# Will this change to a Trainium2 kernel pass its check?

The kernel runs 3 model parts in a row (bertl, olmo1, exaone) on the 8 cores of one Trainium2 chip. It is written with Tile and Bass and kept as a source tree under src/, which a build step joins into one file. The check builds it, runs it in the instruction-level simulator with the race detector on, and compares the outputs with a reference. The source before the change passes.

## The change

~~~diff
--- a/src/schedule.py
+++ b/src/schedule.py
@@ -44,7 +44,6 @@
         o_tables.columns(k)
         b_out.spread(k, ("g_a", "b_a"))
         b_out.residual(k)
-        e_loads.past(k, "k", 0, 2, gate=(k.pe[0], 1))
         bridge(k, 5, 8)
         b_out.add(k, "A")
         b_out.norm(k, "A", A)
@@ -58,8 +57,8 @@
     o_fold.run(k, "q")
     bridge(k, 3, 6)
     o_loads.projections(k, "kv", gate=(k.pe[1], 1))
-    e_loads.past(k, "k", 2, 3)
-    with meeting(k, [*got["A"], *got["B"], t["o_ng"]], sems=4) as m:
+    e_loads.past(k, "k", 0, 3)
+    with meeting(k, [*got["A"], t["o_ng"]], sems=3) as m:
         b_ffn.up(k, "A")
         for i in (0, 2):
             b_ffn.down(k, "A", i, i + 2)
@@ -73,8 +72,7 @@
         o_enter.norm(k)
         b_ffn.down(k, "B", 1, 2)
         o_enter.flip(k)
-        gather(m, 3, t["o_ng"][:], t["o_nt"][:])
-        scatter(m, 2, got["B"], out["B"])
+        gather(m, 2, t["o_ng"][:], t["o_nt"][:])
     o_fold.run(k, "v")
     o_tables.run(k)
     o_enter.residual(k)
@@ -82,29 +80,29 @@
 def olmo1(k):
     t = k.t
     o_loads.gain(k)
-    o_loads.hidden(k, "g", range(6), gate=(k.pe[3], 1))
+    o_loads.hidden(k, "g", range(8), gate=(k.pe[3], 1))
     out, got = ({n: [t[f"o_{x}{n}{h}"] for h in range(2)] for n in "AB"} for x in "sg")
     late = {i: o_attend.Late(k, i) for i in (2, 3)}
-    with meeting(k, [*got["A"], *got["B"], t["o_hgA"]], sems=3) as m:
+    share, late_share = ([t[f"b_{x}{p}"] for p in pieces("B")] for x in "sg")
+    with meeting(k, [*got["A"], *got["B"], t["o_hgA"], *late_share], sems=4) as m:
+        scatter(m, 3, late_share, share)
         o_attend.first(k)
         o_out.project(k, "A")
         scatter(m, 0, got["A"], out["A"])
         o_attend.rest(k)
-        e_keys.run(k, 0, 2)
-        o_attend.second(k)
-        e_keys.run(k, 2, 4)
-        late[2].score()
         o_out.spread(k)
-        o_loads.hidden(k, "g", (6, 7), gate=(k.pe[1], 1))
+        e_keys.run(k, 0, 4)
         o_out.add(k, "A")
         o_out.norm(k, "A")
         o_out.flip(k, "A")
         gather(m, 2, t["o_hgA"][:], t["o_htA"][:])
+        o_attend.second(k)
+        b_close.run(k, "B")
+        late[2].score()
+        e_keys.run(k, 4, 6)
         late[2].turn()
-        b_close.run(k, "B")
-        e_keys.run(k, 4, 6)
+        e_keys.run(k, 6, 8)
         late[2].mix()
-        e_keys.run(k, 6, 8)
         late[3].score()
         o_loads.hidden(k, "u", range(8), gate=(k.pe[0], 1))
         o_loads.down(k, 2, 8)
@@ -116,21 +114,22 @@
         o_out.project(k, "B")
         scatter(m, 1, got["B"], out["B"])
     y0 = {n: k.nc.dram_tensor(f"y0{n}", [8, 128, g.width], BF) for n, g in GROUPS}
-    o_ffn.gates(k, 3, 7)
+    o_ffn.gates(k, 3, 8)
     e_attend.clear(k)
+    o_ffn.ups(k, 0, 2)
     o_out.add(k, "B")
     o_loads.down(k, 0, 2)
     e_loads.queries(k)
     e_loads.past(k, "v", 0, 4)
     with meeting(k, [t["o_hgB"], *y0.values()]) as m:
-        o_ffn.gates(k, 7, 8)
+        o_ffn.ups(k, 2, 3)
         o_out.norm(k, "B")
-        o_ffn.ups(k, 0, 2)
+        o_ffn.ups(k, 3, 5)
         o_out.flip(k, "B")
         gather(m, 0, t["o_hgB"][:], t["o_htB"][:])
         for i, n in enumerate("AB"):
             gather(m, 1 + i, y0[n][:, :, :], t[f"b_y0{n}"][:])
-        o_ffn.ups(k, 2, 8)
+        o_ffn.ups(k, 5, 8)
     store_y0(k, y0)
 def shares_of(k, name):
     return ([[k.t[f"o_d{x}{name}{h}{i}"] for h in range(2)] for i in range(3)] for x in "sg")
@@ -182,30 +181,31 @@
     e_out.add_norm(k, "a", True)
     o_ffn.gate_up(k, "B", 13, 14)
     e_out.flip(k)
-    o_ffn.gate_up(k, "B", 14, 15)
+    o_ffn.gate_up(k, "B", 14, 16)
     e_ffn.run(k)
-    o_ffn.gate_up(k, "B", 15, 16)
     send, recv = shares_of(k, "B")
     with meeting(k, [*sum(recv, []), t["e_parts1"], t["o_allA"], *(t[f"o_allB{i}"] for i in range(3))], sems=8) as m:
+        o_ffn.down(k, "B", 0)
+        scatter(m, 0, recv[0], send[0])
+        send_rows(k, m, 4)
+        store_rows(k, "A")
+        o_ffn.down(k, "B", 1)
+        scatter(m, 1, recv[1], send[1])
         e_out.partial(k, "m", [f"e_wd{i}" for i in range(4)], "e_hid")
         gather_rows(m, 3, t["e_parts1"][:], t["e_part"][:])
-        send_rows(k, m, 4)
-        store_rows(k, "A")
-        o_ffn.down(k, "B", 0)
-        scatter(m, 0, recv[0], send[0])
-        e_out.total(k, "m", "e_parts1")
-        o_ffn.down(k, "B", 1)
-        scatter(m, 1, recv[1], send[1])
-        e_out.add_norm(k, "m", False)
         o_close.run(k, "B", (0,))
+        send_rows(k, m, 5, 0)
+        store_rows(k, "B", 0)
         o_ffn.down(k, "B", 2)
         scatter(m, 2, recv[2], send[2])
+        o_close.run(k, "B", (1,))
+        send_rows(k, m, 6, 1)
+        store_rows(k, "B", 1)
+        e_out.total(k, "m", "e_parts1")
+        e_out.add_norm(k, "m", False)
+        o_close.run(k, "B", (2,))
+        send_rows(k, m, 7, 2)
         for q in range(4):
             k.stores.put(k.outs[2][:, q * 512 : q * 512 + 512], t["e_xb"][32 * q : 32 * q + 16, :])
-        send_rows(k, m, 5, 0)
-        store_rows(k, "B", 0)
-        for i in (1, 2):
-            o_close.run(k, "B", (i,))
-            send_rows(k, m, 5 + i, i)
-            store_rows(k, "B", i)
+        store_rows(k, "B", 2)
 
~~~

## Review

The diff reorders calls inside the meetings of olmo1 and moves the B scatter of the first stage into a meeting with four semaphores. Which files does the source tree hold, and how long is it?

~~~text
$ wc -l src/*
    1 src/NAME
  149 src/bertl/attend.py
   20 src/bertl/close.py
   11 src/bertl/config.py
   28 src/bertl/ffn.py
   25 src/bertl/flip.py
   26 src/bertl/loads.py
   47 src/bertl/out.py
   37 src/bertl/plan.py
  206 src/build.py
   23 src/common/arena.py
   10 src/common/base.py
   48 src/common/consts.py
   20 src/common/exchange.py
    5 src/common/first.py
   31 src/common/order.py
   54 src/common/rows.py
   30 src/common/shares.py
   65 src/common/softmax.py
   33 src/common/stream.py
   17 src/common/vectors.py
   12 src/common/warm.py
  108 src/exaone/attend.py
    5 src/exaone/config.py
   22 src/exaone/ffn.py
   22 src/exaone/keys.py
   30 src/exaone/loads.py
   64 src/exaone/out.py
   24 src/exaone/plan.py
   70 src/exaone/qkv.py
   22 src/main.py
  159 src/olmo1/attend.py
   21 src/olmo1/close.py
    5 src/olmo1/config.py
   29 src/olmo1/enter.py
   74 src/olmo1/ffn.py
   15 src/olmo1/fold.py
   22 src/olmo1/loads.py
   41 src/olmo1/out.py
   43 src/olmo1/plan.py
   30 src/olmo1/qkv.py
   23 src/olmo1/tables.py
  210 src/schedule.py
 1937 total
~~~

The list shows src/schedule.py with 210 lines and separate files per model. From the hunks at lines 44 to 136 of src/schedule.py, this read asks what stands around the moved calls of bertl, and in what order they ran before the change.

~~~text
$ cat -n src/schedule.py | sed -n '1,80p'
1	from src.bertl import attend as b_attend, close as b_close, ffn as b_ffn, flip as b_flip, loads as b_loads, out as b_out
2	from src.bertl import plan as b_plan
3	from src.bertl.config import A, B, GROUPS, pieces
4	from src.common import consts
5	from src.common.base import BF
6	from src.common.exchange import gather, gather_rows, meeting, scatter
7	from src.common.first import Stores
8	from src.common.warm import bridge
9	from src.exaone import attend as e_attend, ffn as e_ffn, keys as e_keys, loads as e_loads, out as e_out
10	from src.exaone import plan as e_plan, qkv as e_qkv
11	from src.olmo1 import attend as o_attend, close as o_close, enter as o_enter, ffn as o_ffn, fold as o_fold, loads as o_loads, out as o_out
12	from src.olmo1 import plan as o_plan, qkv as o_qkv, tables as o_tables
13	from src.olmo1.config import PARTS
14	LIFE = ["start", "b_flip", "b_qkv", "b_attend", "b_out", "b_up", "b_down", "b_close", "o_enter", "o_qkv", "o_attend", "o_out", "e_keys"]
15	LIFE += ["o_ffnA", "o_closeA", "e_qkv", "e_attend", "e_flip", "e_mix", "e_out", "e_norm", "e_ffn", "e_close", "o_upB", "o_downB", "o_closeB", "end"]
16	def place(k, arena):
17	    for table in (consts.table("start", "end"), b_plan.table(), o_plan.table(), e_plan.table()):
18	        arena.place(table, LIFE)
19	def run(k):
20	    bertl(k)
21	    olmo1(k)
22	    group_b(k)
23	def bertl(k):
24	    t = k.t
25	    b_loads.first(k)
26	    k.stores = Stores(k)
27	    consts.make(k.nc, t)
28	    b_loads.vectors(k)
29	    o_loads.first(k)
30	    e_loads.first(k)
31	    e_qkv.tables(k)
32	    b_loads.hidden(k, gate=(k.pe[2], 3))
33	    b_loads.own(k)
34	    o_loads.projections(k, "q")
35	    bridge(k, 7, 14)
36	    b_flip.run(k)
37	    out, got = ({n: [t[f"b_{x}{p}"] for p in pieces(n)] for n in "AB"} for x in "sg")
38	    with meeting(k, [*got["A"], *got["B"], t["b_xgA"], t["b_xgB"]], sems=4) as m:
39	        b_attend.run(k)
40	        b_out.project(k, "A")
41	        scatter(m, 0, got["A"], out["A"])
42	        b_out.project(k, "B")
43	        scatter(m, 1, got["B"], out["B"])
44	        o_tables.columns(k)
45	        b_out.spread(k, ("g_a", "b_a"))
46	        b_out.residual(k)
47	        e_loads.past(k, "k", 0, 2, gate=(k.pe[0], 1))
48	        bridge(k, 5, 8)
49	        b_out.add(k, "A")
50	        b_out.norm(k, "A", A)
51	        b_out.add(k, "B")
52	        b_out.flip(k, "A", A)
53	        gather(m, 2, t["b_xgA"][:], t["b_x1tA"][:])
54	        b_out.norm(k, "B", B)
55	        b_out.flip(k, "B", B)
56	        gather(m, 3, t["b_xgB"][:], t["b_x1tB"][:])
57	    b_out.spread(k, ("g_m", "b_m"))
58	    o_fold.run(k, "q")
59	    bridge(k, 3, 6)
60	    o_loads.projections(k, "kv", gate=(k.pe[1], 1))
61	    e_loads.past(k, "k", 2, 3)
62	    with meeting(k, [*got["A"], *got["B"], t["o_ng"]], sems=4) as m:
63	        b_ffn.up(k, "A")
64	        for i in (0, 2):
65	            b_ffn.down(k, "A", i, i + 2)
66	            scatter(m, i // 2, got["A"][i : i + 2], out["A"][i : i + 2])
67	        b_ffn.up(k, "B")
68	        o_fold.run(k, "k")
69	        o_loads.output(k, gate=(k.pe[3], 1))
70	        e_loads.past(k, "k", 3, 4)
71	        b_close.run(k, "A")
72	        b_ffn.down(k, "B", 0, 1)
73	        o_enter.norm(k)
74	        b_ffn.down(k, "B", 1, 2)
75	        o_enter.flip(k)
76	        gather(m, 3, t["o_ng"][:], t["o_nt"][:])
77	        scatter(m, 2, got["B"], out["B"])
78	    o_fold.run(k, "v")
79	    o_tables.run(k)
80	    o_enter.residual(k)
~~~

The same list names src/olmo1/attend.py, which by its name holds the first, rest, second and Late calls; of these the olmo1 hunk moves second and late[2].score from before o_out.spread and o_out.add to after them. What do o_out.spread and o_out.add write and read?

~~~text
$ grep -rnE '.*' src/olmo1/out.py
1:from src.common import rows, shares, vectors
2:from src.common.order import after, end
3:from src.olmo1.config import EPS, G
4:BANKS = {"A": (0, 1, 2, 5), "B": (6, 4, 7, 5)}
5:def project(k, name):
6:    t, jobs, mix = k.t, [], k.t[f"o_mixT{'AB'.index(name)}"]
7:    for h in range(2):
8:        xs = [mix[:, i, h * 128 : h * 128 + 128] for i in range(2)]
9:        jobs += [(t[f"o_s{name}{h}"], slice(c, c + 512), xs, [t["o_wo"][:, i, c : c + 512] for i in range(2)]) for c in range(0, 2048, 512)]
10:    banks = [k.bank[i] for i in ((0, 1, 2, 4) if name == "A" else (3, 4, 5, 7))]
11:    shares.make(k, f"o_project{name}", jobs, (mix, t["o_wo"]), banks)
12:def add(k, name):
13:    nc, t, made = k.nc, k.t, k.pe[1]
14:    bank, got = k.bank[BANKS[name][0]], [t[f"o_g{name}{h}"] for h in range(2)]
15:    with k.section(f"o_add{name}") as ends:
16:        nc.tensor.matmul(bank[:], t["ident"][:], t[f"o_yd{name}"][:], start=True, stop=False, skip_group_check=True)
17:        made.up(shares.add(k, bank, G.tok, range(4), G.width, got, begun=True)[1])
18:        end(ends, made, bank, t["ident"], t["sel16"], t[f"o_yd{name}"], *got)
19:def spread(k):
20:    vectors.spread(k, "o_spread", [(k.t["o_gm"], k.t["o_vec"], k.t["o_vec"][:], G.parts)], (7,))
21:def norm(k, name):
22:    nc, t = k.nc, k.t
23:    ve, kept = k.ve[3], k.ac[3]
24:    bank, sbank = (k.bank[i] for i in BANKS[name][:2])
25:    x1, h2, tmp = (t[f"o_{n}{name}"] for n in ("x1", "h2", "st"))
26:    with k.section(f"o_norm{name}") as ends:
27:        mean, rstd = rows.stats(k, bank[:], G, tmp[:], sbank, EPS)
28:        rows.apply(k, h2[:], bank[:], mean, rstd, t["o_gm"][:], None, t["o_u"][:])
29:        after(nc.scalar, ve)
30:        kept.up(nc.scalar.copy(x1[:], bank[:]))
31:        end(ends, ve, h2, tmp, sbank, t["o_u"], t["o_gm"], t["eps6"])
32:        end(ends, kept, x1, bank)
33:        end(ends, k.pe[3], t["mean4"])
34:        end(ends, k.po[2], t["half"])
35:def flip(k, name):
36:    t, ve = k.t, k.ve[3]
37:    flips, out = [k.bank[i] for i in BANKS[name][2:]], t[f"o_ht{name}"]
38:    with k.section(f"o_flip{name}") as ends:
39:        rows.flip(k, out, t[f"o_h2{name}"][:], flips, 512, step=4)
40:        end(ends, ve, out, *flips)
(41 lines in all)
~~~

src/olmo1/out.py lines 4 to 40 answer for the A half: add uses bank 0, norm also bank 1, flip banks 2 and 5, and project banks 0, 1, 2, 4. The lines of src/schedule.py show the old place of the scatter of B. Hazards to decide: banks held from o_attend.rest to second, key load gating, semaphores, and got B memory. Does src/olmo1/attend.py keep a bank live across the moved calls?

~~~text
$ cat -n src/olmo1/attend.py | sed -n '82,159p'
82	        end(ends, made, t["o_ng"], *(t[f"o_raw{n}"] for n in "qkv"), t["swap"], bank[3])
83	        end(ends, mixed, t["o_qk0"], t["o_qk1"], t["o_v"], t["o_p"], t["o_pT"], t["o_inv"], t["ident"], t["causal"])
84	        end(ends, soft.exped, *bank[0:2], t["o_sm"])
85	        end(ends, soft.copied, bank[4])
86	        end(ends, soft.recip, t["o_sm"])
87	        end(ends, kept, bank[2])
88	        end(ends, turned, t["o_rope"], t["o_cst"])
89	        end(ends, scaled, t["o_mixT0"], t["o_r"], bank[6])
90	def rest(k):
91	    t, made = k.t, k.pe[3]
92	    with k.section("o_rest") as ends:
93	        made.up(qkv.project(k, 1, 1, k.bank[5]))
94	        for v in range(2):
95	            ins = qkv.values(k, 1, v, k.bank[7])
96	        made.up(ins)
97	        end(ends, made, t["o_ng"], *(t[f"o_raw{n}"] for n in "qkv"), k.bank[5], k.bank[7])
98	def second(k):
99	    nc, t, bank = k.nc, k.t, k.bank
100	    made, raw, turned = k.pe[3], k.ac[3], k.ve[4]
101	    with k.section("o_second") as ends:
102	        for h in range(2):
103	            qkv.keep(k, bank[3 + 2 * h], h, raw)
104	            after(nc.tensor, raw)
105	            made.up(qkv.swap(k, bank[3 + 2 * h], h))
106	        raw.up(nc.scalar.copy(t["o_v"][:, 2:4, :], bank[7][:].rearrange("p (t c) -> p t c", t=2)))
107	        for h in range(2):
108	            nc.vector.wait_ge(raw.sem, 2 + 2 * h)
109	            if h:
110	                after(nc.vector, turned)
111	            qkv.turn(k, 1, h, bank[3 + 2 * h], h, turned, (made.sem, 1 + h))
112	        end(ends, made, t["swap"])
113	        end(ends, raw, t["o_v"], bank[7])
114	        end(ends, turned, t["o_rope"], t["o_cst"], t["o_qk0"], t["o_qk1"], bank[3], bank[5])
115	class Late:
116	    def __init__(self, k, i):
117	        self.k, self.i = k, i
118	        self.a, self.b, self.to = ((3, 5, 4), (3, 5, 7))[i - 2]
119	        scores = [k.bank[j][:, 0 : (i + 1) * P].unsqueeze(1) for j in (self.a, self.b)]
120	        self.soft = Softmax(k, lambda u: (i + 1) * P, lambda u: scores, [k.bank[self.to]], k.t["o_p"], k.t["o_sm"], k.t["o_inv"][:, i - 2 : i - 1, :])
121	        self.po, self.ro = (k.bank[j][:].rearrange("p (h c) -> p h c", h=2) for j in (6, 2))
122	    def score(self):
123	        k, t, soft = self.k, self.k.t, self.soft
124	        with k.section(f"o_score{self.i}") as ends:
125	            score(k, soft, 0, self.i)
126	            soft.best(0)
127	            soft.expo(0)
128	            soft.inverse(0)
129	            end(ends, soft.scored, t["o_qk0"], t["o_qk1"], t["ident"], t["causal"])
130	            end(ends, soft.exped, k.bank[self.a], k.bank[self.b], t["o_p"], t["o_sm"])
131	            end(ends, soft.recip, t["o_sm"], t["o_inv"])
132	    def turn(self):
133	        k, t, soft = self.k, self.k.t, self.soft
134	        with k.section(f"o_turn{self.i}") as ends:
135	            soft.turn(0, wait=False)
136	            copy(k, soft, 0, self.i)
137	            end(ends, soft.flipped, t["o_p"], t["ident"])
138	            end(ends, soft.copied, t["o_pT"], k.bank[self.to])
139	    def mix(self):
140	        k, t, nc = self.k, self.k.t, self.k.nc
141	        mixed, kept, scaled = k.pe[2], k.ac[1], k.ve[3]
142	        last = self.i == 3
143	        with k.section(f"o_mix{self.i}") as ends:
144	            if last:
145	                for h in range(2):
146	                    for u in range(2):
147	                        ins = nc.tensor.matmul(self.ro[:, h, u * P : (u + 1) * P], t["o_inv"][:, u, h : h + 1].to_broadcast([P, P]), t["ident"][:], start=True, stop=True, skip_group_check=True)
148	                mixed.up(ins)
149	                nc.scalar.wait_ge(mixed.sem, 1)
150	                kept.up(nc.scalar.copy(t["o_r"][:], self.ro))
151	                end(ends, kept, k.bank[2])
152	                end(ends, mixed, t["o_inv"], t["ident"])
153	            mix(k, None, 0, self.i, self.po, mixed)
154	            end(ends, mixed, t["o_v"], t["o_pT"], k.bank[6])
155	            if last:
156	                nc.vector.wait_ge(kept.sem, 1)
157	                nc.vector.wait_ge(mixed.sem, 2)
158	                scale(k, 1, self.po, scaled)
159	                end(ends, scaled, t["o_mixT1"], t["o_r"], k.bank[6])
~~~

The lines show that o_rest at lines 93 to 95 writes banks 5 and 7 and second reads both at lines 103 to 111, while o_out.spread names bank 7 and flip A bank 5. The diff now puts spread and flip between them. Which lines of src/common order the accesses and define a section?

~~~text
$ grep -rnE '.*' src/common/order.py
1:from contextlib import contextmanager
2:class Count:
3:    def __init__(self, tc, name):
4:        self.sem, self.n, self.past = tc.alloc_semaphore(name), 0, 0
5:    def up(self, ins, by=1):
6:        ins.then_inc(self.sem, by)
7:        self.n += by
8:        return self.n
9:class Kit:
10:    def __init__(self, tc, ins, outs):
11:        self.tc, self.nc, self.ins, self.outs = tc, tc.nc, ins, outs
12:        for name, n in (("pe", 4), ("ac", 4), ("ve", 5), ("po", 3)):
13:            setattr(self, name, [Count(tc, f"{name}{i}") for i in range(n)])
14:        self.counts = [*self.pe, *self.ac, *self.ve, *self.po]
15:        self.t = {}
16:    @contextmanager
17:    def section(self, name):
18:        for c in self.counts:
19:            c.past, c.n = c.past + c.n, 0
20:        ends, done = [], {}
21:        with self.tc.tile_critical(name=name, done=done):
22:            yield ends
23:            for c in self.counts:
24:                if c.n:
25:                    done[c.sem, c.n] = []
26:            for c, n, tensors in ends:
27:                done.setdefault((c.sem, n), []).extend(x[:] for x in tensors)
28:def end(ends, count, *tensors, at=None):
29:    ends.append((count, count.n if at is None else at, tensors))
30:def after(engine, count):
31:    engine.wait_ge(count.sem, count.n)
~~~

The same import line of src/olmo1/out.py names vectors as the module that o_out.spread calls with the tuple (7,). Does spread there write k.bank at that index, and what does it write and then read?

~~~text
$ grep -rnE '.*' src/common/vectors.py
1:from src.common.order import end
2:SEL = {2: "sel2", 4: "sel4"}
3:def add(k, bank, rows, parts, width):
4:    return k.nc.tensor.matmul(bank[:, 0:width], k.t[SEL[parts]][:], rows, start=False, stop=False, skip_group_check=True)
5:def spread(k, name, jobs, banks):
6:    nc, made, done = k.nc, k.pe[2], k.ac[2]
7:    with k.section(name) as ends:
8:        for i, (dst, src, rows, parts) in enumerate(jobs):
9:            bank, width = k.bank[banks[i % len(banks)]], dst.shape[1]
10:            if i >= len(banks):
11:                nc.tensor.wait_ge(done.sem, i - len(banks) + 1)
12:            made.up(nc.tensor.matmul(bank[:, 0:width], k.t[SEL[parts]][:], rows, start=True, stop=True))
13:            nc.scalar.wait_ge(made.sem, i + 1)
14:            done.up(nc.scalar.copy(dst[:], bank[:, 0:width]))
15:            end(ends, done, dst)
16:            end(ends, made, src, k.t[SEL[parts]])
17:        end(ends, done, *(k.bank[b] for b in banks[: len(jobs)]))
~~~

Line 15 of src/olmo1/out.py opens k.section, and lines 14 and 37 index k.bank. Where are section and bank defined, and are the banks fixed tiles?

~~~text
$ grep -rnE 'def section|\.section =|k\.bank =|self\.bank|bank = |class Kernel|tile_critical' src
src/olmo1/tables.py:13:        bank = k.bank[1][:].bitcast(BF)
src/olmo1/attend.py:27:    nc, t, bank = k.nc, k.t, k.bank
src/olmo1/attend.py:99:    nc, t, bank = k.nc, k.t, k.bank
src/olmo1/out.py:24:    bank, sbank = (k.bank[i] for i in BANKS[name][:2])
src/bertl/flip.py:14:            bank = k.bank[i][:].bitcast(BF)
src/bertl/close.py:7:    bank, sbank = (k.bank[i] for i in ((0, 1) if name == "A" else (3, 4)))
src/bertl/attend.py:18:    nc, t, bank = k.nc, k.t, k.bank
src/bertl/out.py:32:    bank, sbank = (k.bank[i] for i in BANKS[name][:2])
src/common/arena.py:9:        k.bank = [nc.alloc_psum_tensor(f"bank{i}", [P, 512], F32) for i in range(8)]
src/common/shares.py:11:            bank = banks[n % len(banks)]
src/common/stream.py:22:            with self.k.tc.tile_critical(name=f"{name}{i}", done=done):
src/common/order.py:17:    def section(self, name):
src/common/order.py:21:        with self.tc.tile_critical(name=name, done=done):
src/common/softmax.py:49:        bank = self.tbank[u % len(self.tbank)][:].bitcast(BF)
src/exaone/qkv.py:41:    u, v, rs, bank = t["e_u"], t["e_v"], t["e_rs"], k.bank[4]
src/exaone/out.py:7:    bank = k.bank[5]
src/exaone/out.py:20:    bank = k.bank[6]
src/exaone/out.py:56:        bank = k.bank[4][:].bitcast(BF)
src/exaone/keys.py:9:            bank = banks[u % 4][:].bitcast(BF)
~~~

src/common/vectors.py line 12 writes k.bank at the given index with start=True, and src/common/arena.py line 9 makes eight fixed banks. src/common/order.py lines 26 and 27 enter the tensors of ends into done after the section's body. The memory hazard of late shares b_gB and b_sB is open: which life spans does src/bertl/plan.py, the plan that src/schedule.py line 18 places, give them?

~~~text
$ cat -n src/bertl/plan.py | sed -n '1,37p'
1	from src.bertl.config import GROUPS, SPREAD, pieces
2	from src.common.arena import KB
3	from src.common.base import BF, F32, P
4	def table():
5	    rows = [(f"b_x{i}", (99 + 2 * i) * KB, (P, 1024), BF, "start", "b_flip") for i in range(6)]
6	    rows += [(f"b_xt{b}", (111 + 6 * b) * KB, (P, 8, 384), BF, "b_flip", "b_attend") for b in range(2)]
7	    rows += [(f"b_w{n}", (123 + 2 * i) * KB, (P, 8, P), BF, "start", "b_attend") for i, n in enumerate("qkv")]
8	    for b in range(2):
9	        rows += [(f"b_{n}t{b}", 129 * KB + 768 * (2 * i + b), (P, 384), BF, "b_qkv", "b_attend") for i, n in enumerate("qk")]
10	        rows += [(f"b_v{b}", 132 * KB + 768 * b, (P, 3, P), BF, "b_qkv", "b_attend")]
11	        rows += [(f"b_r{b}", 145 * KB + 512 + 768 * b, (P, 384), BF, "b_attend", "b_attend")]
12	        rows += [(f"b_pT{b}", 136 * KB + 512 + 4608 * b, (P, 2, 3, 384), BF, "b_attend", "b_attend")]
13	    rows += [("b_p", 133 * KB + 512, (P, 2, 2, 384), BF, "b_attend", "b_attend"), ("b_sm", 192 * KB + 512, (P, 2, 4), F32, "b_attend", "b_attend"), ("b_inv", 192 * KB + 544, (P, 6, 2), BF, "b_attend", "b_attend")]
14	    rows += [("b_wo", 147 * KB, (P, 1024), BF, "start", "b_out")]
15	    for i, n in enumerate(SPREAD):
16	        rows += [(f"b_{n}A", (183 + i) * KB, (P, 512), BF, "b_attend", "b_close"), (f"b_{n}B", 15 * KB + 512 * i, (P, 256), BF, "b_attend", "o_out")]
17	    rows += [("b_vecA", 3 * KB, (2, 6, 512), BF, "start", "b_close"), ("b_vecB", 12 * KB, (4, 6, 256), BF, "start", "o_out")]
18	    rows += [("b_xo", 189 * KB, (96, 1024), BF, "start", "b_out")]
19	    rows += [(f"b_b{n}", 192 * KB + 32 * i, (P, 4 if n == "up" else 1), F32, "start", "b_down") for i, n in enumerate(("q", "k", "up"))]
20	    rows += [("b_bv", 192 * KB + 256, (P, P), BF, "start", "b_attend")]
21	    rows += [("b_mixT", 199 * KB + 512, (P, 6, P), BF, "b_attend", "b_out")]
22	    rows += [("b_wup", 35 * KB, (P, 8, 512), BF, "start", "b_down"), ("b_wdn", 43 * KB, (P, 4, 1024), BF, "start", "o_enter")]
23	    for n, g in GROUPS:
24	        a = n == "A"
25	        rows += [
26	            (f"b_z{n}", (195 if a else 17) * KB, (P, g.width), F32, "b_out", "b_close" if a else "o_out"),
27	            (f"b_hid{n}", (63 if a else 67) * KB, (P, 4, 8 * g.tok), BF, "b_up", "b_down" if a else "o_enter"),
28	            (f"b_x1{n}", 93 * KB + (0 if a else 1024), (P, g.width), BF, "b_out", "o_out"),
29	            (f"b_st{n}", 98 * KB + (0 if a else 64), (P, 12), F32, "b_out", "o_out"),
30	            (f"b_y0{n}", 204 * KB + (0 if a else 1024), (P, g.width), BF, "b_close", "o_out"),
31	        ]
32	    for n, at, to in (("A", 94 * KB + 512, 51), ("B", 95 * KB + 512, 59)):
33	        width = 512 if n == "A" else 256
34	        rows += [(f"b_x1t{n}", at, (P, width), BF, "b_out", "b_up"), (f"b_xg{n}", to * KB, (P, 8, width), BF, "b_out", "b_down")]
35	    for i, n in enumerate((*pieces("A"), *pieces("B"))):
36	        rows += [(f"b_{x}{n}", (at + 2 * i) * KB, (P, 1024), BF, "b_attend", last) for x, at, last in (("s", 69, "o_enter"), ("g", 81, "o_out" if n in pieces("B") else "b_close"))]
37	    return rows
~~~

Line 36 of src/bertl/plan.py ends the b_s shares at o_enter and the b_g shares of B at o_out, while the changed olmo1 reads b_sB in its own meeting. That leaves a memory hazard where b_sB lies. Does src/olmo1/plan.py, the third table of src/schedule.py line 17, put tensors there from o_qkv or o_attend on?

~~~text
$ cat -n src/olmo1/plan.py | sed -n '1,43p'
1	from src.common.arena import KB
2	from src.common.base import BF, F32, P
3	def table():
4	    rows = [(f"o_raw{n}", at * KB, (P, 16, 256), BF, first, "o_qkv") for n, at, first in (("q", 155, "start"), ("k", 139, "b_up"), ("v", 147, "b_up"))]
5	    rows += [("o_fold", 163 * KB, (P, 4, 256), F32, "b_out", "b_down")]
6	    rows += [(f"o_cs{i}", (9 + i) * KB, (P, 4, P), BF, "start", "o_enter") for i in range(2)]
7	    rows += [("vec_a", 11 * KB, (P, 4, 4), BF, "start", "b_flip"), ("cols", 205 * KB + 512, (P, 16), F32, "b_flip", "b_down")]
8	    rows += [("o_cst", 194 * KB, (P, 2, 512), BF, "o_enter", "o_qkv")]
9	    rows += [("o_n0", 96 * KB, (P, 512), BF, "b_close", "o_enter"), ("o_nt", 97 * KB, (P, 512), BF, "b_close", "o_enter")]
10	    rows += [("o_ng", 175 * KB, (P, 8, 512), BF, "o_enter", "o_qkv")]
11	    rows += [("o_rope", 77 * KB, (P, 4, 2, 256), BF, "o_qkv", "o_attend")]
12	    rows += [(f"o_qk{h}", (188 + 2 * h) * KB, (P, 2, 512), BF, "o_qkv", "o_attend") for h in range(2)]
13	    rows += [("o_v", 192 * KB, (P, 4, 256), BF, "o_qkv", "o_attend")]
14	    rows += [("o_p", 184 * KB, (P, 2, 2, 512), BF, "o_attend", "o_attend"), ("o_pT", 163 * KB, (P, 2, 2, 512), BF, "o_attend", "o_attend")]
15	    rows += [(f"o_mixT{i}", (198 + i) * KB, (P, 2, 256), BF, "o_attend", "o_out") for i in range(2)]
16	    rows += [("o_r", 201 * KB, (P, 2, 256), BF, "o_attend", "o_attend")]
17	    rows += [("o_sm", 205 * KB + 704, (P, 2, 4), F32, "o_attend", "o_attend"), ("o_inv", 205 * KB + 736, (P, 2, 2), BF, "o_attend", "o_attend")]
18	    rows += [("o_st0", 205 * KB + 768, (P, 12), F32, "b_close", "o_enter")]
19	    rows += [("o_wo", 131 * KB, (P, 2, 2048), BF, "b_out", "o_out")]
20	    for n, x, at in (("A", "s", (123, 127)), ("A", "g", (107, 111)), ("B", "s", (147, 151)), ("B", "g", (99, 103))):
21	        rows += [(f"o_{x}{n}{h}", at[h] * KB, (P, 2048), BF, "o_attend", "o_out") for h in range(2)]
22	    rows += [(f"o_wg{i}", (35 + 4 * i) * KB, (P, 2, 1024), BF, "o_qkv", "o_upB") for i in range(8)]
23	    rows += [(f"o_wu{i}", (67 + 4 * i) * KB, (P, 2, 1024), BF, "o_ffnA", "o_upB") for i in range(8)]
24	    rows += [(f"o_wd{j}", (99 + 4 * j) * KB, (P, 2048), BF, "o_ffnA", "o_downB") for j in range(8)]
25	    rows += [("o_gm", 183 * KB, (P, 512), BF, "o_attend", "o_out"), ("o_vec", 200 * KB, (4, 512), BF, "o_qkv", "o_out"), ("o_hid", 131 * KB, (P, 8, 256), BF, "o_ffnA", "o_downB")]
26	    rows += [("o_u", 196 * KB, (P, 512), F32, "o_out", "e_keys")]
27	    rows += [("o_sgA", 163 * KB, (P, 8, 256), BF, "o_ffnA", "o_ffnA")]
28	    rows += [("o_sg", 163 * KB, (P, 2, 256), BF, "o_closeA", "o_upB")]
29	    for i, n in enumerate("AB"):
30	        rows += [
31	            (f"o_yd{n}", (202 + i) * KB, (P, 512), BF, "o_enter", "o_out"),
32	            (f"o_x1{n}", (175 + 2 * i) * KB, (P, 512), F32, "o_out", "o_close" + n),
33	            (f"o_h2{n}", (179 + i) * KB, (P, 512), BF, "o_out", "o_ffnA"),
34	            (f"o_ht{n}", (181 + i) * KB, (P, 512), BF, "o_out", "o_ffnA"),
35	            (f"o_hg{n}", (184 if i else 167) * KB, (P, 8, 512), BF, "e_keys" if i else "o_out", "o_upB" if i else "o_ffnA"),
36	            (f"o_st{n}", 205 * KB + 832 + 64 * i, (P, 12), F32, "o_out", "o_out"),
37	        ]
38	    rows += [("o_y1A", 164 * KB, (P, 512), BF, "o_closeA", "end"), ("o_allA", 51 * KB, (P, 8, 512), BF, "o_downB", "end")]
39	    for i in range(3):
40	        rows += [(f"o_allB{i}", (59 + 8 * i) * KB, (P, 8, 512), BF, "o_downB", "end"), (f"o_y1B{i}", (83 + i) * KB, (P, 512), BF, "o_downB", "end")]
41	        for n, first, last in (("A", "o_ffnA", "o_closeA"), ("B", "o_downB", "o_closeB")):
42	            rows += [(f"o_d{x}{n}{h}{i}", (base + 4 * h + (0, 2, 3)[i]) * KB, (P, 512 if i else 1024), BF, first, last) for x, base in (("s", 135), ("g", 143)) for h in range(2)]
43	    return rows
~~~

src/olmo1/plan.py line 11 puts o_rope of 4 KB at 77 KB, where b_sB also lies (69 plus 2 times 4), so reads of b_sB and writes of o_rope must be ordered. The diff also runs keys 2 to 4 ahead of second, joined with keys 0 to 2 in e_keys.run(k, 0, 4). Which banks and tiles does src/exaone/keys.py write there?

~~~text
$ cat -n src/exaone/keys.py | sed -n '1,22p'
1	from src.common.base import BF, P
2	from src.common.order import end
3	def run(k, lo, hi, by_act=False):
4	    nc, t = k.nc, k.t
5	    flipped, by_ve, by_ac, freed = k.pe[0], k.ve[0], k.ac[0], {}
6	    banks = [k.bank[i] for i in (1, 2, 4, 0)]
7	    with k.section(f"e_keys{lo}") as ends:
8	        for u in range(lo, hi):
9	            bank = banks[u % 4][:].bitcast(BF)
10	            if u >= lo + 4:
11	                nc.tensor.wait_ge(*freed[u - 4])
12	            for i in range(8):
13	                src = t[f"e_kp{u // 2}"][:, 2 * (u % 2) + i // 4, 2 * (i % 4) : 2 * (i % 4) + 2, :].rearrange("p c e -> p (c e)")
14	                ins = nc.tensor.transpose(bank[:, i * P : (i + 1) * P], src, t["ident"][:])
15	            made = flipped.up(ins)
16	            out = t[f"e_kT{u // 2}"][:, 2 * (u % 2) : 2 * (u % 2) + 2, :].rearrange("p b s -> p (b s)")
17	            engine, copy, by = (nc.scalar, nc.scalar.copy, by_ac) if by_act or u % 2 else (nc.vector, nc.vector.tensor_copy, by_ve)
18	            engine.wait_ge(flipped.sem, made)
19	            freed[u] = by.sem, by.up(copy(out, bank))
20	            end(ends, by, t[f"e_kT{u // 2}"], banks[u % 4])
21	            end(ends, flipped, t[f"e_kp{u // 2}"])
22	        end(ends, flipped, t["ident"])
~~~

o_rope shares 77 KB to 81 KB with the two b_sB pieces. Meeting and scatter are the other side of that hazard. How does src/common/exchange.py take its semaphores and register the reads of the shares?

~~~text
$ cat -n src/common/exchange.py | sed -n '1,20p'
1	from contextlib import contextmanager
2	from src.common.base import GROUP
3	@contextmanager
4	def meeting(k, recvs, stream=None, sems=None):
5	    with k.tc.collective(replica_groups=GROUP, shared_outs=[r[:] for r in recvs], sems=sems or len(recvs), stream=stream) as cc:
6	        yield cc
7	def scatter(cc, i, recvs, sends):
8	    n = 0
9	    for recv, send in zip(recvs, sends):
10	        n += cc.remote_dma_broadcast_einops(recv[:], send[:], remote_sem=cc.sems[i], rearrange="R (S i) f -> S (R i) f", sizes={"i": 16})
11	    cc.wait_inc(cc.sems[i], n, acquire=[recv[:] for recv in recvs])
12	def gather(cc, i, recv, send):
13	    to = "S p R f" if recv.shape[1] == 8 else "S R p f"
14	    n = cc.remote_dma_broadcast_einops(recv, send, remote_sem=cc.sems[i], repeat="R p f -> " + to)
15	    cc.wait_inc(cc.sems[i], n, acquire=[recv])
16	def gather_rows(cc, i, recv, send):
17	    n = 0
18	    for q in range(4):
19	        n += cc.remote_dma_broadcast_einops(recv[:, q, :], send[32 * q : 32 * q + 16, :], remote_sem=cc.sems[i], repeat="R i f -> S (R i) f")
20	    cc.wait_inc(cc.sems[i], n, acquire=[recv])
~~~

src/olmo1/attend.py line 93 calls qkv.project for bank 5, and lines 103 and 106 keep banks 3, 5 and 7. What do project, values and keep in src/olmo1/qkv.py write and copy, and is anything of banks 5 or 7 saved before second?

~~~text
$ cat -n src/olmo1/qkv.py | sed -n '1,30p'
1	from src.common.base import ACT, ALU, P
2	from src.olmo1.config import SCALE
3	TILES = [(4 * q + b, b * 128 + q * 64) for b in range(4) for q in range(2)]
4	def project(k, g, h, bank):
5	    for i, n in enumerate("qk"):
6	        for j, (kt, at) in enumerate(TILES):
7	            w, x = k.t[f"o_raw{n}"][:, kt, 128 * h : 128 * h + 128], k.t["o_ng"][:, :, at + 32 * g : at + 32 * g + 32]
8	            ins = k.nc.tensor.matmul(bank[:, 256 * i : 256 * i + 256], w, x, start=not i and not j, stop=j == 7, skip_group_check=True)
9	    return ins
10	def values(k, g, v, bank):
11	    for j, (kt, at) in enumerate(TILES):
12	        for r in range(4):
13	            x = k.t["o_ng"][:, 4 * v + r, at + 32 * g : at + 32 * g + 32]
14	            to = bank[32 * r : 32 * r + 32, v * 256 : v * 256 + 256]
15	            ins = k.nc.tensor.matmul(to, x, k.t["o_rawv"][:, kt, :], start=not v and not j, stop=j == 7, skip_group_check=True)
16	    return ins
17	def keep(k, bank, ring, count):
18	    for i, scale in enumerate((SCALE, 1.0)):
19	        count.up(k.nc.scalar.activation(k.t["o_rope"][:, ring, i, :], bank[:, 256 * i : 256 * i + 256], ACT.Copy, scale=scale))
20	def swap(k, bank, ring):
21	    return k.nc.tensor.matmul(bank[:], k.t["swap"][:], k.t["o_rope"][:, ring, :, :].rearrange("p n c -> p (n c)"), start=True, stop=True)
22	def turn(k, g, h, bank, ring, count, swapped):
23	    nc, t = k.nc, k.t
24	    cos, sin = (t["o_cst"][:, i, 256 * g : 256 * g + 256].unsqueeze(1).to_broadcast([P, 2, 256]) for i in (0, 1))
25	    a, b = t["o_rope"][:, 2, :, :], t["o_rope"][:, 3, :, :]
26	    count.up(nc.vector.tensor_tensor(a, t["o_rope"][:, ring, :, :], cos, ALU.mult))
27	    nc.vector.wait_ge(*swapped)
28	    count.up(nc.vector.tensor_tensor(b, bank[:].rearrange("p (n c) -> p n c", n=2), sin, ALU.mult))
29	    nc.vector.wait_ge(count.sem, count.n)
30	    return count.up(nc.vector.tensor_tensor(t[f"o_qk{h}"][:, :, 256 * g : 256 * g + 256], a, b, ALU.add))
~~~

e_keys uses banks 1, 2, 4 and 0; scatter sends the shares and then calls cc.wait_inc with the receive buffers in acquire; qkv.py project and values leave their results in the bank, and second is what copies banks 3, 5 and 7 out. How does the check end when spread and flip A have rewritten banks 7 and 5 first?

## Verdict

1. The change moves o_out.spread, add, norm and flip of A from after o_attend.second to before it, and delays the scatter of b_sB into the olmo1 meeting.
2. src/olmo1/attend.py lines 93 to 96: rest leaves query and key projections of head 1 in bank 5 and values in bank 7. Second reads them at lines 103 to 111. For bank 5 the copy out happens in keep (src/olmo1/qkv.py lines 17 to 19), called from second; for bank 7 it is line 106 of second itself.
3. Before, second was called ahead of spread and flip of A, so call order guarded the contents against these two.
4. Now src/olmo1/out.py line 20 gives spread bank 7, and src/common/vectors.py line 12 writes it with start=True, 512 columns for o_gm. Line 106 of attend.py then copies gains into o_v as values. Flip A is given banks 2 and 5 (out.py lines 4 and 37), so bank 5 is likely also rewritten. This hazard should fire.
5. The sections register banks with end, so the accesses are likely ordered: stale contents, not a race. The banks are fixed tensors (src/common/arena.py line 9), so the read is of written memory. Values stay finite, likely.
6. e_keys uses banks 1, 2, 4, 0 (src/exaone/keys.py line 6), not 3, 5 or 7: closed for those.
7. b_sB and o_rope share 77 KB to 81 KB. The late scatter is called before o_attend.first, yet the library's ordering was not read: open, weighed lower. The semaphore indices and the key-load gate, which the change drops, are also open.

Forecast: wrong values.

## The check

~~~text
tile_stack_bertl_olmo1_exaone.py: 41 modules, 1773 lines
Relative error of output 0 in the simulator: 3.572e-03
Relative error of output 1 in the simulator: 4.558e-01
Relative error of output 2 in the simulator: 9.200e-03
E   AssertionError: relative error 4.558167e-01 > 2e-2 in output 1
E   assert 0.45581666729865833 < 0.02
1 failed
~~~

## Finding the cause

The check gave wrong values in output 1, error 4.558e-01, as the clobbered banks 5 and 7 would. Output 1 may also be touched by the moved gates and ups calls around o_out.add and norm of B. Which banks do gates and ups of src/olmo1/ffn.py use, beside bank 6 and 4 of B?

~~~text
$ cat -n src/olmo1/ffn.py | sed -n '1,74p'
1	from src.common import shares
2	from src.common.base import ACT, ALU, P
3	from src.common.order import after, end
4	from src.common.shares import by_core, by_piece
5	from src.olmo1.config import PARTS
6	TILES = [(4 * q + b, b * P + q * 32) for b in range(4) for q in range(4)]
7	def project(k, name, n, j, bank):
8	    for i, (kt, at) in enumerate(TILES):
9	        w = k.t[f"o_w{n}{kt // 2}"][:, kt % 2, j * P : (j + 1) * P]
10	        ins = k.nc.tensor.matmul(bank[:, 0:256], w, k.t[f"o_hg{name}"][:, :, at : at + 32], start=i == 0, stop=i == 15)
11	    return ins
12	def gates(k, lo, hi):
13	    nc, t = k.nc, k.t
14	    made, acted = k.pe[0], k.ac[0]
15	    with k.section(f"o_gates{lo}") as ends:
16	        for j in range(lo, hi):
17	            if j >= lo + 4:
18	                nc.tensor.wait_ge(acted.sem, j - lo - 3)
19	            made.up(project(k, "A", "g", j, k.bank[j % 4]))
20	            nc.scalar.wait_ge(made.sem, j - lo + 1)
21	            acted.up(nc.scalar.activation(t["o_sgA"][:, j, :], k.bank[j % 4][:, 0:256], ACT.Silu))
22	        end(ends, made, *(t[f"o_wg{i}"] for i in range(8)), t["o_hgA"])
23	        end(ends, acted, t["o_sgA"], *(k.bank[j % 4] for j in range(lo, min(hi, lo + 4))))
24	def ups(k, lo, hi):
25	    nc, t = k.nc, k.t
26	    made, done = k.pe[0], k.ve[0]
27	    with k.section(f"o_ups{lo}") as ends:
28	        for j in range(lo, hi):
29	            if j >= lo + 4:
30	                nc.tensor.wait_ge(done.sem, j - lo - 3)
31	            made.up(project(k, "A", "u", j, k.bank[j % 4]))
32	            nc.vector.wait_ge(made.sem, j - lo + 1)
33	            done.up(nc.vector.tensor_tensor(by_piece(t["o_hid"][:, j, :], 2), by_core(k.bank[j % 4][:, 0:256], 2), by_core(t["o_sgA"][:, j, :], 2), ALU.mult))
34	        end(ends, made, t["o_hgA"], *(t[f"o_wu{i}"] for i in range(8)))
35	        end(ends, done, t["o_sgA"], t["o_hid"], *(k.bank[j % 4] for j in range(lo, min(hi, lo + 4))))
36	def gate_up(k, name, lo, hi):
37	    nc, t = k.nc, k.t
38	    made = {"g": k.pe[0], "u": k.pe[1]}
39	    acted, done = k.ac[0], k.ve[0]
40	    hid, sg = t["o_hid"], t["o_sg"]
41	    with k.section(f"o_up{name}{lo}") as ends:
42	        used = set()
43	        for u in range(lo, hi):
44	            j, n = u // 2, "gu"[u % 2]
45	            bank, free = k.bank[u % 4], (acted, done)[u % 2]
46	            if u - 4 >= lo:
47	                nc.tensor.wait_ge(free.sem, free.n - 1)
48	            made[n].up(project(k, name, n, j, bank))
49	            used.add((n, u % 4))
50	            if n == "g":
51	                after(nc.scalar, made["g"])
52	                if u - 3 >= lo:
53	                    nc.scalar.wait_ge(done.sem, done.n - 1)
54	                acted.up(nc.scalar.activation(sg[:, j % 2, :], bank[:, 0:256], ACT.Silu))
55	            else:
56	                after(nc.vector, made["u"])
57	                if u > lo:
58	                    after(nc.vector, acted)
59	                done.up(nc.vector.tensor_tensor(by_piece(hid[:, j, :], 2), by_core(bank[:, 0:256], 2), by_core(sg[:, j % 2, :], 2), ALU.mult))
60	        last = made["gu"[(hi - 1) % 2]]
61	        end(ends, last, t[f"o_hg{name}"])
62	        for n in {n for n, _ in used}:
63	            end(ends, made[n], *(t[f"o_w{n}{i}"] for i in range(8)))
64	            end(ends, acted if n == "g" else done, sg, *(k.bank[b] for m, b in used if m == n))
65	        if done.n:
66	            end(ends, done, hid)
67	def down(k, name, part):
68	    t, jobs = k.t, []
69	    for q in PARTS[part]:
70	        at = 512 * (q - PARTS[part][0])
71	        for h in range(2):
72	            xs = [t["o_hid"][:, j, h * P : h * P + P] for j in range(8)]
73	            jobs.append((t[f"o_ds{name}{h}{part}"], slice(at, at + 512), xs, [t[f"o_wd{j}"][:, 512 * q : 512 * q + 512] for j in range(8)]))
74	    shares.make(k, f"o_down{name}{part}", jobs, (t["o_hid"], *(t[f"o_wd{j}"] for j in range(8))), k.bank[0:4])
~~~

Gates and ups use banks j modulo 4, so 0 to 3, while B norm and flip have 6, 4, 7, 5: closed. The cure weighed is second before spread. The A norm now precedes both late scores, as keys 0 to 4 did before the change too: does src/exaone/plan.py put e_kT or e_kp where live olmo1 tiles, such as o_u at 196 KB, lie?

~~~text
$ cat -n src/exaone/plan.py | sed -n '1,24p'
1	from src.common.arena import KB
2	from src.common.base import BF, F32, P
3	def table():
4	    rows = [("e_g", 2048, (P, 64), BF, "start", "b_flip"), ("e_cs", 2176, (P, 2, 32), BF, "start", "b_flip"), ("e_tab", 206 * KB + 512, (P, 2, 64), F32, "start", "e_qkv")]
5	    rows += [(f"e_kp{i}", (19 + 4 * i) * KB, (P, 4, 8, 64), BF, "b_up", "e_keys") for i in range(4)]
6	    rows += [(f"e_kT{i}", (3 + 4 * i) * KB, (P, 4, 512), BF, "e_keys", "e_attend") for i in range(4)]
7	    rows += [(f"e_vp{i}", (19 + 4 * i) * KB, (P, 4, 8, 64), BF, "o_ffnA", "e_mix") for i in range(4)]
8	    rows += [(f"e_w{n}", at * KB, (P, 16, m), BF, "o_ffnA", "e_qkv") for n, at, m in (("q", 151, 256), ("k", 159, 64), ("v", 161, 64))]
9	    rows += [(f"e_wo{i}", (192 + 4 * i) * KB, (P, 2048), BF, "o_ffnA", "e_out") for i in range(2)]
10	    rows += [("e_wg", 135 * KB, (P, 16, 512), BF, "e_qkv", "e_ffn"), *((f"e_wu{i}", (151 + 4 * i if i < 3 else 19) * KB, (P, 4, 512), BF, "e_attend" if i < 3 else "e_out", "e_ffn") for i in range(4))]
11	    rows += [(f"e_wd{i}", (3 + 4 * i) * KB, (P, 2048), BF, "e_flip", "e_close") for i in range(4)]
12	    rows += [("e_xr", 167 * KB, (P, 4, 512), BF, "o_closeA", "e_qkv"), ("e_parts0", 171 * KB, (P, 4, 512), BF, "o_closeA", "e_norm"), ("e_parts1", 167 * KB, (P, 4, 512), BF, "e_ffn", "e_close")]
13	    rows += [("e_x1", 175 * KB, (P, 512), F32, "e_qkv", "e_close"), ("e_y", 179 * KB, (P, 512), F32, "e_out", "e_close"), ("e_part", 181 * KB, (P, 512), BF, "e_out", "e_close")]
14	    rows += [(f"e_g{n}", (182 + i) * KB, (P, 512), BF, "o_closeA", "e_close") for i, n in enumerate("am")]
15	    rows += [("e_qb", 200 * KB, (P, 16, 32), BF, "o_ffnA", "e_attend"), ("e_xT", 201 * KB, (P, 17, 16), BF, "o_ffnA", "e_qkv")]
16	    rows += [("e_mT", 201 * KB + 544, (P, 2, 32), BF, "o_ffnA", "e_out"), ("e_hid", 201 * KB + 672, (P, 4, 32), BF, "o_ffnA", "e_close")]
17	    rows += [("e_kn", 201 * KB + 928, (P, 16), BF, "e_attend", "e_attend"), ("e_rs", 201 * KB + 960, (P, 2), F32, "e_qkv", "e_qkv")]
18	    rows += [("e_u", 202 * KB, (P, 2, 64), F32, "e_qkv", "e_qkv"), ("e_v", 202 * KB + 512, (P, 2, 64), F32, "e_qkv", "e_qkv"), ("e_qd", 203 * KB, (P, 2, 2, 64), BF, "e_qkv", "e_attend")]
19	    rows += [("e_vn", 203 * KB + 512, (16, 64), BF, "e_qkv", "e_mix"), ("e_sm", 203 * KB + 640, (P, 8), F32, "e_attend", "e_mix"), ("e_pnm", 203 * KB + 672, (P, 16), BF, "e_attend", "e_flip")]
20	    rows += [("e_pn", 203 * KB + 704, (16, P), BF, "e_flip", "e_mix"), *((f"e_p{i}", (204 - 39 * i) * KB, (P, 4, P), BF, "e_attend", "e_flip") for i in range(2))]
21	    rows += [("e_pT", 179 * KB, (P, 2, 4, P), BF, "e_flip", "e_mix"), ("e_m", 181 * KB, (P, 256), BF, "e_mix", "e_mix")]
22	    rows += [("e_xb", 165 * KB, (P, 512), BF, "e_out", "e_close"), ("e_x1h", 166 * KB, (P, 256), BF, "e_norm", "e_ffn")]
23	    rows += [("e_sg", 166 * KB + 512, (P, 4, 16), BF, "e_ffn", "e_ffn"), ("e_ss", 166 * KB + 640, (P, 2), F32, "e_out", "e_close")]
24	    return rows
~~~

src/exaone/plan.py shows e_kT0 and e_kT1 at 3 KB to 11 KB, below b_vecB at 12 KB, and e_kp at 19 KB upward, so the e_kT tiles that keys 0 to 4 write before b_close of B end below b_vecB; o_u at 196 KB is clear too. Does restoring second before spread cure output 1?

The check reports relative error 4.558e-01 in output 1 and small errors in outputs 0 and 2. rest (src/olmo1/attend.py lines 93 to 95) leaves head 1's query and key projection in bank 5 and the values in bank 7; nothing copies them out before second, at lines 103 and 106. The change moved o_attend.second below o_out.spread and o_out.flip of A. spread writes the o_gm gains into bank 7 with start=True (src/common/vectors.py line 12), and flip is given banks 2 and 5 (src/olmo1/out.py lines 4 and 37). Second then takes gains as values and, likely, transposed h2 as queries, and the late attention tiles use them. The cure is to call second directly after rest.

~~~diff
--- a/src/schedule.py
+++ b/src/schedule.py
@@ -90,13 +90,13 @@
         o_out.project(k, "A")
         scatter(m, 0, got["A"], out["A"])
         o_attend.rest(k)
+        o_attend.second(k)
         o_out.spread(k)
         e_keys.run(k, 0, 4)
         o_out.add(k, "A")
         o_out.norm(k, "A")
         o_out.flip(k, "A")
         gather(m, 2, t["o_hgA"][:], t["o_htA"][:])
-        o_attend.second(k)
         b_close.run(k, "B")
         late[2].score()
         e_keys.run(k, 4, 6)
~~~

The build is expected to succeed and output 1 to fall below the 2e-2 limit, with outputs 0 and 2 unchanged. The late b_sB scatter against o_rope was not closed by reading; a race there would be the likeliest remaining failure.

~~~text
tile_stack_bertl_olmo1_exaone.py: 41 modules, 1773 lines
Relative error of output 0 in the simulator: 3.572e-03
Relative error of output 1 in the simulator: 6.363e-03
Relative error of output 2 in the simulator: 9.200e-03
1 passed
~~~

The fix was run again with one part left out at a time (lines of the changed kernel):
- src/schedule.py:93: needed; without it: E   concourse.bass_interp.WorkerFailure: Worker process crashed during simulation: 3 (exit code 1), 4 (exit code 1), 6 (exit code 1), 8 (exit code 1)
- src/schedule.py:99: needed; without it: E   AssertionError: relative error 4.752960e-01 > 2e-2 in output 1

## Why

In src/olmo1/attend.py, rest leaves head 1's query and key projection in bank 5 and values in bank 7, and second copies them out. The change put o_out.spread, which writes the o_gm gains into bank 7, and o_out.flip of A, which is given banks 2 and 5, between the two. Output 1 ended at relative error 4.558e-01; with second moved directly after rest it came to 6.363e-03 and the check passed. With the later call kept as well, the error was 4.753e-01, but there the first call's swaps had also rewritten banks 3 and 5. The runs do not separate bank 5 from bank 7. In these runs output 1 was wrong when a call of second followed spread and flip of A, and held when its one call stood between rest and both.

Read before the verdict: src/schedule.py:1-80, src/olmo1/attend.py:82-159, src/bertl/plan.py:1-37, src/olmo1/plan.py:1-43, src/exaone/keys.py:1-22, src/common/exchange.py:1-20, src/olmo1/qkv.py:1-30.
